# Will this change to a Trainium2 kernel pass its check?

The kernel runs 3 model parts in a row (lintf, moonenc, read2) on the 8 cores of one Trainium2 chip. It is written with Tile and Bass and kept as a source tree under src/, which a build step joins into one file. The check builds it, runs it in the instruction-level simulator with the race detector on, and compares the outputs with a reference. The source before the change passes.

## The change

~~~diff
--- a/src/common/arena.py
+++ b/src/common/arena.py
@@ -20,7 +20,7 @@
     "lintf.mix": (0, 1, 0),
     "lintf.project": (0, 1), "lintf.norm2": (2, 3),
     "lintf.up": (0, 1, 2, 3, 4, 5, 6, 7), "lintf.down": (0, 1, 2, 3),
-    "lintf.finish": 0, "lintf.rest": (1, 6),
+    "lintf.finish": 0, "lintf.rest": (1, 6), "lintf.totals": (6, 0),
     "moon.angles": 5, "moon.norm": (7, 5), "moon.k_q": (0, 2), "moon.v": (4, 5), "moon.heads": (3, 6),
     "moon.scores": (0, 1),
     "moon.rows": 4, "moon.by_token": 7, "moon.weights": (5, 6),
--- a/src/lintf/layer.py
+++ b/src/lintf/layer.py
@@ -41,7 +41,7 @@
     with exchange.open_(k, 2, t.part[1]) as cc:
         send_tiles(k, cc, t.part[1], t.yq)
 def total(k, t):
-    other.total(k, t)
+    return other.Total(k, t)
 def keep_rows(k, t):
     rows = k.nc.dram_tensor("y0_mine", [96, 1024], BF)
     for y0, cols in zip(t.y0, (slice(0, FIRST), slice(FIRST, WIDTH))):
--- a/src/lintf/rest.py
+++ b/src/lintf/rest.py
@@ -1,9 +1,9 @@
 from src.common.arena import PSUM
-from src.common.core import counts, touch, whole
+from src.common.core import counts
 from src.common.products import product
 from src.lintf import finish
 from src.lintf.config import FIRST, HALF, TILES
-BANKS = PSUM["lintf.rest"]
+BANKS, TOTALS = PSUM["lintf.rest"], PSUM["lintf.totals"]
 class Groups:
     def __init__(self, k, t, first, x=None):
         self.k, self.t, self.first, self.x, self.count = k, t, first, x, TILES
@@ -27,15 +27,20 @@
         done[(k.e3, self.count)] = [t.hidT, t.w_dn, *(t.yq[i] for i in sorted(tiles)), *(k.banks[b] for b in BANKS)]
         if self.x is not None:
             done[(k.e1, 1)] = [self.x, t.y0[0]]
-def total(k, t):
-    done = {}
-    with k.tc.tile_critical(name="lintf_rest", done=done):
-        touch(k.nc.vector, t.y0[1])
+class Total:
+    def __init__(self, k, t):
+        self.k, self.t = k, t
+    def fill(self):
         for h in range(2):
-            finish.total(k, t, 1, h, BANKS[h]).then_inc(k.mm, 1)
-            k.nc.vector.wait_ge(k.mm, h + 1)
-            finish.add(k, t, 1, h, BANKS[h]).then_inc(k.mm_d, 1)
-        counts(done, (k.mm, 2))
-        done[(k.mm_d, 2)] = [t.y0[1], t.part[1], t.res, k.const.ones, k.const.b_mdown, k.const.ident, *(k.banks[b] for b in BANKS)]
-        whole(done)
+            if h:
+                self.k.nc.tensor.wait_ge(self.k.mm_d, 1)
+            finish.total(self.k, self.t, 1, h, TOTALS[h]).then_inc(self.k.e0, 1)
+    def after(self):
+        for h in range(2):
+            self.k.nc.vector.wait_ge(self.k.e0, h + 1)
+            finish.add(self.k, self.t, 1, h, TOTALS[h]).then_inc(self.k.e1, 1)
+    def end(self, done):
+        k, t = self.k, self.t
+        counts(done, (k.e0, 2))
+        done[(k.e1, 2)] = [t.y0[1], t.part[1], t.res, k.const.ones, k.const.b_mdown, k.const.ident, *(k.banks[b] for b in TOTALS)]
 
--- a/src/moonenc/layer.py
+++ b/src/moonenc/layer.py
@@ -10,11 +10,19 @@
         enter.run(k, t, l, rows, beside)
         gain = exchange.scatter(cc, 0, t.got[:HEAD], t.out[:], "R e S n t -> S e R n t")
         exchange.arrived(cc, 0, gain, t.got)
-def attend_and_share(k, t, l, idle):
+def attend_and_share(k, t, l, idle, between=None):
+    if between:
+        attend.run(k, t, l, idle)
+        between()
+        with exchange.open_(k, 1, t.mixA) as cc:
+            share(k, t, cc)
+        return
     with exchange.open_(k, 1, t.mixA) as cc:
         attend.run(k, t, l, idle)
-        gain = exchange.scatter(cc, 0, t.mixA[:], t.mixT[:], "R e S t -> S e R t")
-        exchange.arrived(cc, 0, gain, t.mixA)
+        share(k, t, cc)
+def share(k, t, cc):
+    gain = exchange.scatter(cc, 0, t.mixA[:], t.mixT[:], "R e S t -> S e R t")
+    exchange.arrived(cc, 0, gain, t.mixA)
 def finish(k, t, l, idle, beside=None):
     tail.run(k, t, l, idle, beside)
 def round_rows(k, t):
--- a/src/read2/gate.py
+++ b/src/read2/gate.py
@@ -1,21 +1,22 @@
 from src.common.arena import PSUM
-from src.common import constants, flips, warm
+from src.common import constants, flips
 from src.common.core import Act, Alu, counts, touch, whole
 from src.common.products import product
 from src.read2 import roots
 from src.read2.config import HID, KT, rows_of
 class Fold:
-    def __init__(self, k, t):
-        self.k, self.t = k, t
-    def fill(self):
-        warm.inline(self.k, PSUM["idle"], 13)
+    def __init__(self, k, t, other):
+        self.k, self.t, self.other = k, t, other
+        self.fill = other.fill
     def after(self):
         k, t, gain = self.k, self.t, constants.column(self.k, "read2_g_m")
+        self.other.after()
         for kk in range(KT):
             n, w = rows_of(kk), t.w_gu[:, kk].rearrange("p j n -> p (j n)")
             put = k.nc.vector.tensor_scalar(w[:n], w[:n], gain[:n, kk:kk + 1], None, op0=Alu.mult)
         put.then_inc(k.e3, 1)
     def end(self, done):
+        self.other.end(done)
         done[(self.k.e3, 1)] = [self.t.w_gu, self.k.const.cols]
 def hidden(k, t):
     nc, ps = k.nc, k.banks[PSUM["read.gate"]]
--- a/src/read2/layer.py
+++ b/src/read2/layer.py
@@ -1,8 +1,8 @@
 from src.common import exchange
 from src.common.core import BF
 from src.read2 import enter, gate, gather, merge, readout
-def fold(k, t):
-    return gate.Fold(k, t)
+def fold(k, t, other):
+    return gate.Fold(k, t, other)
 def clear(k, t):
     merge.clear(k, t)
 def enter_and_share(k, t, x):
--- a/src/schedule.py
+++ b/src/schedule.py
@@ -45,14 +45,11 @@
     n = weights.run("load_table0", n, moonenc_plan.qkvo_loads(mt, ins, 1) + dn1 + tables[:2], pace=4)
     moonenc.enter_and_share(k, mt, 1, mt.x)
     table.run(k, rt, 0)
-    moonenc.attend_and_share(k, mt, 1, 4)
+    moonenc.attend_and_share(k, mt, 1, 4, lambda: lintf.share_rest(k, lt))
     table.run(k, rt, 1)
-    n = weights.run("load_read", n, read2_plan.mlp_loads(rt, ins), pace=5)
-    moonenc.finish(k, mt, 1, 0, read2.fold(k, rt))
-    lintf.share_rest(k, lt)
-    n = weights.run("load_table5", n, tables[5:])
+    n = weights.run("load_read", n, read2_plan.mlp_loads(rt, ins) + tables[5:], pace=5)
+    moonenc.finish(k, mt, 1, 0, read2.fold(k, rt, lintf.total(k, lt)))
     read2.enter_and_share(k, rt, mt.x)
-    lintf.total(k, lt)
     y0 = lintf.keep_rows(k, lt)
     read2.clear(k, rt)
     moonenc.round_rows(k, mt)
~~~

## Review

The change moves the lintf exchange and total into the moonenc phase. In what order does the schedule call the phases, and which tiles does each receive?

~~~text
$ cat -n src/schedule.py | sed -n '1,75p'
1	from src.common import constants, core, norms, own, stream
2	from src.lintf import fold
3	from src.lintf import layer as lintf
4	from src.lintf import plan as lintf_plan
5	from src.moonenc import layer as moonenc
6	from src.moonenc import plan as moonenc_plan
7	from src.read2 import layer as read2
8	from src.read2 import plan as read2_plan
9	from src.read2 import table
10	def run(tc, ins, outs):
11	    k = core.Core(tc)
12	    k.const, k.norm, k.own = constants.place(k), norms.place(k), own.place(k)
13	    lt, mt, rt = lintf_plan.place(k), moonenc_plan.place(k), read2_plan.place(k)
14	    with tc.manual_schedule():
15	        program(k, lt, mt, rt, ins, outs)
16	    k.close()
17	def program(k, lt, mt, rt, ins, outs):
18	    weights = stream.Stream(k)
19	    tables = read2_plan.table_loads(rt, ins)
20	    n = weights.run("load_first", 0, lintf_plan.first_loads(lt, ins), queues=lintf_plan.FIRST_QUEUES)
21	    norms.prepare(k)
22	    constants.prepare(k)
23	    fold.selectors(k, lt)
24	    own.prepare(k)
25	    small = constants.late_loads(k.const, ins) + moonenc_plan.angle_loads(mt, ins)
26	    n = weights.run("load_lintf", n, lintf_plan.later_loads(lt, ins) + moonenc_plan.qkvo_loads(mt, ins, 0) + small)
27	    lintf.attend_and_share(k, lt)
28	    constants.turn_late(k)
29	    lintf.fold_up(k, lt, 5)
30	    lintf.project_and_share(k, lt)
31	    moonenc.heads(k, mt)
32	    moonenc.tables(k, mt)
33	    (up0, dn0), (up1, dn1) = (moonenc_plan.mlp_loads(mt, ins, l) for l in range(2))
34	    n = weights.run("load_moon0", n, up0 + dn0 + tables[2:3], pace=1)
35	    lintf.expand_and_share(k, lt, 10)
36	    table.run(k, rt, 2)
37	    lintf.finish(k, lt)
38	    n = weights.run("load_table3", n, tables[3:5], pace=2)
39	    moonenc.enter_and_share(k, mt, 0, lt.y0[0], lintf.rest(k, lt, 0, mt.x))
40	    table.run(k, rt, 3)
41	    n = weights.run("load_moon1", n, up1, pace=3)
42	    moonenc.attend_and_share(k, mt, 0, 4)
43	    table.run(k, rt, 4)
44	    moonenc.finish(k, mt, 0, 0, lintf.rest(k, lt, 6))
45	    n = weights.run("load_table0", n, moonenc_plan.qkvo_loads(mt, ins, 1) + dn1 + tables[:2], pace=4)
46	    moonenc.enter_and_share(k, mt, 1, mt.x)
47	    table.run(k, rt, 0)
48	    moonenc.attend_and_share(k, mt, 1, 4)
49	    table.run(k, rt, 1)
50	    n = weights.run("load_read", n, read2_plan.mlp_loads(rt, ins), pace=5)
51	    moonenc.finish(k, mt, 1, 0, read2.fold(k, rt))
52	    lintf.share_rest(k, lt)
53	    n = weights.run("load_table5", n, tables[5:])
54	    read2.enter_and_share(k, rt, mt.x)
55	    lintf.total(k, lt)
56	    y0 = lintf.keep_rows(k, lt)
57	    read2.clear(k, rt)
58	    moonenc.round_rows(k, mt)
59	    read2.gate_and_share(k, rt)
60	    table.run(k, rt, 5)
61	    read2.sum_and_share(k, rt)
62	    halves = [(y0[:, 512 * c:512 * c + 512], outs[0][:, 512 * c:512 * c + 512]) for c in range(2)]
63	    read2.read_and_share(k, rt, halves, (mt.y1[:], outs[1]), 7)
64	    read2.finish(k, rt, outs[2], 30)
~~~

The schedule lines showed that share_rest and total stood after moonenc.finish of layer 1, and that the table5 load stood after share_rest. Which banks does each PSUM entry name, and how is SBUF placed?

~~~text
$ cat -n src/common/arena.py | sed -n '1,80p'
1	from concourse import mybir
2	BF, F32 = mybir.dt.bfloat16, mybir.dt.float32
3	SIZE = {BF: 2, F32: 4}
4	REGIONS = {
5	    "const": (0, 6400),
6	    "mail": (6400, 3392),
7	    "moon": (9792, 66560),
8	    "table": (76352, 55296),
9	    "flip": (131648, 55296),
10	    "live": (186944, 25888),
11	}
12	TOTAL = 212832
13	BANKS, PAIRED = 8, 4
14	PSUM = {
15	    "lintf.flip": (0, 1),
16	    "lintf.sums": (5, 6, 7, 5),
17	    "lintf.qkv": (2, 3), "lintf.heads": 5,
18	    "lintf.rows": 4,
19	    "lintf.scores": 6, "lintf.state": 7,
20	    "lintf.mix": (0, 1, 0),
21	    "lintf.project": (0, 1), "lintf.norm2": (2, 3),
22	    "lintf.up": (0, 1, 2, 3, 4, 5, 6, 7), "lintf.down": (0, 1, 2, 3),
23	    "lintf.finish": 0, "lintf.rest": (1, 6),
24	    "moon.angles": 5, "moon.norm": (7, 5), "moon.k_q": (0, 2), "moon.v": (4, 5), "moon.heads": (3, 6),
25	    "moon.scores": (0, 1),
26	    "moon.rows": 4, "moon.by_token": 7, "moon.weights": (5, 6),
27	    "moon.mix": (7, 0, 2),
28	    "moon.project": 0, "moon.up": (1, 2, 3), "moon.down": 4,
29	    "read.enter": 0, "read.gate": 0, "read.roots": (1, 5), "read.hid": 2, "read.down": (3, 4),
30	    "read.logits": (0, 1, 2, 3), "read.flip": (4, 5), "read.out": (6, 7), "read.merge": (0, 4),
31	    "table": (0, 1, 2, 3),
32	    "idle": 6,
33	}
34	class Arena:
35	    def __init__(self, nc):
36	        self.nc, self.base, self.placed = nc, -(-nc.sbuf_base // 32) * 32, {}
37	        self.slab = nc.sbuf_tensor("slab", [128, TOTAL // 4], F32)
38	        self.slab.__enter__()
39	    def close(self):
40	        self.slab.__exit__(None, None, None)
41	    def place(self, name, region, at, shape, dtype):
42	        first, size = REGIONS[region]
43	        need = SIZE[dtype]
44	        for n in shape[1:]:
45	            need *= n
46	        assert at % 32 == 0 and at + need <= size, f"{name}: {at} + {need} bytes in {region} ({size})"
47	        assert name not in self.placed, name
48	        self.placed[name] = self.nc.alloc_sbuf_tensor_at(name, list(shape), dtype, offset=self.base + first + at)
49	        return self.placed[name]
50	    def place_all(self, prefix, rows):
51	        out = type(prefix, (), {})()
52	        for name, region, at, shape, dtype in rows:
53	            setattr(out, name, self.place(f"{prefix}_{name}", region, at, shape, dtype))
54	        return out
~~~

The arena lines showed that moon.project and moon.norm use banks 0 and 7, 5, while the new lintf.totals uses 6 and 0, so bank 0 may be shared inside one critical block. Where does tail.run call end?

~~~text
$ cat -n src/moonenc/tail.py | sed -n '1,22p'
1	from src.common import norms, warm
2	from src.common.core import counts, touch, whole
3	from src.moonenc import mlp, outproj
4	from src.moonenc.plan import weight
5	def run(k, t, l, idle, beside=None):
6	    done, c, b = {}, k.const, k.banks
7	    with k.tc.tile_critical(name=f"moon_tail{l}", done=done):
8	        touch(k.nc.vector, t.x, t.h, t.hT)
9	        touch(k.nc.scalar, t.hT, t.gT)
10	        touch(k.nc.gpsimd, k.norm.root)
11	        warm.inline(k, 4, idle)
12	        outproj.run(k, t, l)
13	        mlp.run(k, t, l, beside)
14	        more = norms.finish(k, done, 1)
15	        counts(done, (k.flip, 2), (k.flip_a, 1), (k.flip_d, 1), (k.mm, 5), (k.mm_a, 3))
16	        done[(k.mm, 1)] = [weight(t, "w_o", l)]
17	        done[(k.mm_d, 2)] = [
18	            t.x, t.h, t.hT, t.mixA, t.gT, *(weight(t, n, l) for n in ("w_up", "w_dn", "b_dn")), c.ident, c.late_f, c.ones, *b, *more,
19	        ]
20	        if beside:
21	            beside.end(done)
22	        whole(done)
~~~

Which semaphores, banks and engines does the mlp of the moonenc tail use?

~~~text
$ cat -n src/moonenc/mlp.py | sed -n '1,36p'
1	from src.common.arena import PSUM
2	from src.common.core import Act, Alu
3	from src.common.products import product
4	from src.moonenc import norm
5	from src.moonenc.config import GROUPS, KP, KT, OWN, WIDTH
6	from src.moonenc.plan import weight
7	def up(k, t, l, g):
8	    w, (first, last) = weight(t, "w_up", l), GROUPS[g]
9	    for m in range(first, last):
10	        rows = [KP] * (KT - 1) + [KP + 1]
11	        steps = [(w[:rows[kk], kk, 128 * m:128 * m + 128], t.hT[:rows[kk], kk, :]) for kk in range(KT)]
12	        put = product(k, k.banks[PSUM["moon.up"][g]][:, OWN * (m - first):OWN * (m - first + 1)], steps)
13	    put.then_inc(k.mm, 1)
14	def gelu(k, t, g):
15	    first, last = GROUPS[g]
16	    k.nc.scalar.wait_ge(k.mm, 2 + g)
17	    k.nc.scalar.activation(t.gT[:, first:last, :].rearrange("p m t -> p (m t)"), k.banks[PSUM["moon.up"][g]][:, :OWN * (last - first)],
18	                           Act.Gelu_apprx_tanh).then_inc(k.mm_a, 1)
19	def run(k, t, l, beside):
20	    nc = k.nc
21	    norm.run(k, t, t.x[:], "moonenc_g_m", l, 0, 0, 0, 13, beside)
22	    norm.ready(k, 0, 0)
23	    nc.scalar.preload_act_table(Act.Gelu_apprx_tanh)
24	    for g in range(3):
25	        up(k, t, l, g)
26	        gelu(k, t, g)
27	    nc.scalar.preload_act_table(Act.Exp)
28	    out, w = k.banks[PSUM["moon.down"]][:OWN, :WIDTH], weight(t, "w_dn", l)
29	    nc.tensor.matmul(out, k.const.ones[:1, :OWN], weight(t, "b_dn", l)[:], start=True, stop=False)
30	    for g, (first, last) in enumerate(GROUPS):
31	        nc.tensor.wait_ge(k.mm_a, g + 1)
32	        for m in range(first, last):
33	            put = nc.tensor.matmul(out, t.gT[:, m, :], w[:, m, :], start=False, stop=m == 12)
34	    put.then_inc(k.mm, 1)
35	    nc.vector.wait_ge(k.mm, 5)
36	    nc.vector.tensor_tensor(t.x[:], out, t.x[:], op=Alu.add).then_inc(k.mm_d, 1)
~~~

Which semaphore counts do the products and the vector reads of the moonenc outproj use?

~~~text
$ cat -n src/moonenc/outproj.py | sed -n '1,12p'
1	from src.common.arena import PSUM
2	from src.common.core import Alu
3	from src.common.products import product
4	from src.moonenc.config import HEADS, OWN, WIDTH
5	from src.moonenc.plan import weight
6	def run(k, t, l):
7	    nc, w = k.nc, weight(t, "w_o", l)
8	    product(k, k.banks[PSUM["moon.project"]][:OWN, :WIDTH], [(t.mixA[:, h, :], w[:, h, :]) for h in range(HEADS)]).then_inc(k.mm, 1)
9	    nc.tensor.nop().then_inc(k.pace, 1)
10	    nc.vector.wait_ge(k.mm, 1)
11	    nc.vector.tensor_tensor(t.x[:], k.banks[PSUM["moon.project"]][:OWN, :WIDTH], t.x[:], op=Alu.add).then_inc(k.mm_d, 1)
12	    nc.vector.drain()
~~~

Which banks, counts and engines does the moonenc norm use?

~~~text
$ cat -n src/moonenc/norm.py | sed -n '1,30p'
1	from src.common.arena import PSUM
2	from src.common import constants, flips, norms, warm
3	from src.moonenc.config import EPS, KP, KT, OWN
4	BANKS = PSUM["moon.norm"]
5	def run(k, t, x, gain, l, flipped, left_a, left_d, idle, beside=None):
6	    nc = k.nc
7	    gains = constants.column(k, gain, 4 * l)
8	    norms.stats(k, 0, x, OWN, EPS)
9	    norms.shift(k, 0, OWN)
10	    norms.scale(k, 0, t.h[:], x, OWN, nc.vector)
11	    if beside:
12	        beside.fill()
13	    else:
14	        warm.inline(k, PSUM["idle"], idle)
15	    nc.tensor.wait_ge(k.scaled, 1)
16	    for g in range(2):
17	        nc.tensor.wait_ge((k.flip_a, k.flip_d)[g], (left_a, left_d)[g])
18	        blocks = [t.h[:, n::KT] for n in (2 * g, 2 * g + 1)]
19	        flips.flip(k, BANKS[g], blocks, OWN).then_inc(k.flip, 1)
20	        engine = (nc.scalar, nc.vector)[g]
21	        engine.wait_ge(k.flip, flipped + g + 1)
22	        for j in range(2):
23	            n = 2 * g + j
24	            put = flips.gain_out(engine, t.hT[:KP, n, :], k.half(BANKS[g])[:KP, j * OWN:(j + 1) * OWN], gains[:KP, n:n + 1])
25	        put.then_inc((k.flip_a, k.flip_d)[g], 1)
26	    if beside:
27	        beside.after()
28	def ready(k, left_a, left_d):
29	    k.nc.tensor.wait_ge(k.flip_a, left_a + 1)
30	    k.nc.tensor.wait_ge(k.flip_d, left_d + 1)
~~~

The new Total calls total and add of lintf/finish.py. Which tiles and engines do these two functions use?

~~~text
$ cat -n src/lintf/finish.py | sed -n '1,27p'
1	from src.common.arena import PSUM
2	from src.common.core import Alu, counts, touch, whole
3	from src.common.products import product, row_of_ones
4	from src.lintf.config import FIRST, HALF, OWN
5	BANK = PSUM["lintf.finish"]
6	def columns(c, h):
7	    if c == 0:
8	        return slice(0, FIRST), slice(0, FIRST)
9	    return slice(FIRST + HALF * h, FIRST + HALF * h + HALF), slice(HALF * h, HALF * h + HALF)
10	def total(k, t, c, h, bank):
11	    cols, mine = columns(c, h)
12	    parts = [(k.const.ident[:OWN, :OWN], t.part[c][:, r, mine]) for r in range(8)]
13	    return product(k, k.banks[bank][:OWN, :mine.stop - mine.start], [row_of_ones(k, OWN, k.const.b_mdown[:, cols]), *parts])
14	def add(k, t, c, h, bank):
15	    cols, mine = columns(c, h)
16	    return k.nc.vector.tensor_tensor(t.y0[c][:, mine], k.banks[bank][:OWN, :mine.stop - mine.start], t.res[:, cols], op=Alu.add)
17	def first(k, t):
18	    done = {}
19	    with k.tc.tile_critical(name="lintf_finish", done=done):
20	        touch(k.nc.vector, t.y0[0])
21	        total(k, t, 0, 0, BANK).then_inc(k.mm, 1)
22	        k.nc.tensor.nop().then_inc(k.pace, 1)
23	        k.nc.vector.wait_ge(k.mm, 1)
24	        add(k, t, 0, 0, BANK).then_inc(k.mm_d, 1)
25	        counts(done, (k.mm, 1))
26	        done[(k.mm_d, 1)] = [t.y0[0], t.part[0], t.res, k.const.ones, k.const.b_mdown, k.const.ident, k.banks[BANK]]
27	        whole(done)
~~~

The lines showed that Total.fill waits for mm_d at 1, which the add in outproj line 11 raises, before bank 0 is written, and that the change drops the touch of y0[1]. The hazards are the lost touch of y0[1], the reuse of bank 0 and the early arrival of part[1]. Where do the lintf tiles lie?

~~~text
$ cat -n src/lintf/plan.py | sed -n '1,59p'
1	from src.common.core import BF, F32
2	def place(k):
3	    t = k.arena.place_all("lintf", [
4	        *((f"x{i}", "table", 2048 * i, (128, 1024), BF) for i in range(6)),
5	        ("xT", "table", 12288, (128, 8, 768), BF),
6	        *((f"w_{n}", "table", 24576 + 2048 * j, (128, 8, 128), BF) for j, n in enumerate("qkv")),
7	        ("high", "table", 30720, (6, 384), BF),
8	        ("pairs", "table", 31488, (6, 384), BF),
9	        ("rows", "table", 32256, (6, 6, 128), BF),
10	        ("six", "table", 33792, (128, 6, 6), BF),
11	        ("b6", "table", 33888, (128, 8, 6), BF),
12	        ("sel", "table", 34016, (128, 12), BF), ("low", "table", 34048, (6, 1), F32), ("one", "table", 34080, (128, 1), F32),
13	        ("e", "table", 39936, (128, 3, 256), F32),
14	        ("w_g", "table", 43008, (128, 8, 3, 128), BF),
15	        ("qk", "table", 33792 + 320, (128, 3, 384), BF),
16	        ("g_row", "table", 36864, (1, 1024), BF), ("b_row", "table", 50688, (1, 1024), BF), ("b_qkv", "table", 52736, (1, 384), BF),
17	        ("state", "table", 53504, (128, 2, 65), BF),
18	        ("g_cols", "const", 1440, (128, 8), F32),
19	        ("w_o", "flip", 0, (128, 8, 1024), BF),
20	        ("w_up", "flip", 16384, (128, 8, 512), BF),
21	        ("b_up", "flip", 54272, (128, 4), F32),
22	        ("w_dn", "moon", 54912, (128, 4, 1024), BF),
23	        *((f"h2A{c}", "flip", 32768 + 3072 * c, (128, 8, 2, 96), BF) for c in range(4)),
24	        ("hidT", "table", 0, (128, 4, 6, 128), BF),
25	        ("part0", "flip", 0, (96, 8, 416), BF), ("part1", "moon", 0, (96, 8, 608), BF),
26	        ("sT", "live", 0, (128, 6, 2, 256), BF),
27	        ("qkT", "live", 6144, (128, 3, 768), BF),
28	        *((f"yp{i}", "live", 2048 * i, (128, 416), BF) for i in range(6)),
29	        *((f"yq{i}", "table", 46080 + 1216 * i, (128, 608), BF) for i in range(6)),
30	        ("va", "flip", 51200, (128, 6, 2, 65), BF),
31	        ("mix", "live", 13856, (128, 6, 128), BF),
32	        ("mixT", "mail", 0, (128, 8, 6, 16), BF),
33	        ("mixA", "mail", 1856, (128, 8, 96), BF),
34	        ("res", "live", 13856, (96, 1024), F32),
35	        *((f"h2T{c}", "mail", 384 * c, (128, 2, 96), BF) for c in range(4)),
36	        ("h2", "live", 19616, (96, 1024), BF),
37	        ("y0_0", "mail", 0, (96, 416), BF), ("y0_1", "moon", 9984, (96, 608), BF),
38	    ])
39	    t.x = [getattr(t, f"x{i}") for i in range(6)]
40	    t.w = [t.w_q, t.w_k, t.w_v]
41	    t.y0 = [t.y0_0, t.y0_1]
42	    t.h2A, t.h2T = [t.h2A0, t.h2A1, t.h2A2, t.h2A3], [t.h2T0, t.h2T1, t.h2T2, t.h2T3]
43	    t.yp, t.yq = ([getattr(t, f"{name}{i}") for i in range(6)] for name in ("yp", "yq"))
44	    t.part = [t.part0, t.part1]
45	    return t
46	def first_loads(t, ins):
47	    rows = [(t.g_row, t.g_row[:], ins["lintf_g_a"].rearrange("(o n) -> o n", o=1)), (t.b_row, t.b_row[:], ins["lintf_b_a"].rearrange("(o n) -> o n", o=1))]
48	    x = [(t.x[i], t.x[i][:], ins["lintf_x"][128 * i:128 * i + 128, :]) for i in range(6)]
49	    w = [(t.w[j], t.w[j][:], ins["lintf_w_" + n].rearrange("(p k) n -> p k n", p=128)) for j, n in enumerate("qkv")]
50	    own = [(t.b_qkv, t.b_qkv[:, 128 * j:128 * j + 128], ins["lintf_b_" + n].rearrange("(o n) -> o n", o=1)) for j, n in enumerate("qkv")]
51	    return [*rows, w[0], w[1], w[2], x[1], x[0], *own, *x[2:]]
52	FIRST_QUEUES = (0, 1, 0, 1, 0, 1) + 8 * (0,)
53	def later_loads(t, ins):
54	    loads = []
55	    for w, n, order, parts in ((t.w_o, "w_o", "(k p)", 4), (t.w_up, "w_mup", "(p k)", 2), (t.w_dn, "w_mdown", "(k p)", 2)):
56	        src = ins["lintf_" + n].rearrange(f"{order} n -> p k n", p=128)
57	        step = src.shape[1] // parts
58	        loads += [(w, w[:, c * step:(c + 1) * step, :], src[:, c * step:(c + 1) * step, :]) for c in range(parts)]
59	    return loads
~~~

Where do the moonenc tiles lie, compared with part[1] and y0[1]?

~~~text
$ cat -n src/moonenc/plan.py | sed -n '1,56p'
1	from src.common.core import BF, F32
2	from src.moonenc.config import KP
3	def place(k):
4	    rows = [(f"w_{n}{l}", "moon", 3328 * j, (KP, 4, 416), BF) for j, n in enumerate("qkv") for l in range(2)]
5	    rows += [(f"w_o{l}", "moon", 9984, (52, 8, 416), BF) for l in range(2)]
6	    for l in range(2):
7	        at = 16640 + 24960 * l
8	        rows += [
9	            (f"w_up{l}", "moon", at, (KP + 1, 4, 1664), BF),
10	            (f"w_dn{l}", "moon", at + 13312, (128, 13, 416), BF),
11	            (f"b_dn{l}", "moon", at + 24128, (1, 416), BF),
12	        ]
13	    return k.arena.place_all("moon", rows + [
14	        ("pT", "live", 0, (128, 4608), BF),
15	        ("turn", "live", 0, (96, 4, 8, 16, 2), F32),
16	        ("out", "live", 4096, (52, 8, 3, 96), BF),
17	        ("vB", "live", 4608, (52, 768), BF),
18	        ("gT", "live", 0, (128, 13, 96), BF),
19	        ("got", "live", 17952, (128, 8, 3, 96), BF),
20	        ("kB", "flip", 51200, (128, 768), BF),
21	        ("qB", "flip", 52736, (128, 768), BF),
22	        ("V", "flip", 54304, (128, 6, 53), BF),
23	        ("mix", "live", 9216, (128, 6, 52), BF),
24	        ("mixT", "live", 9856, (52, 8, 96), BF),
25	        ("hd_k", "live", 9216, (96, 8, 52), BF),
26	        ("hd_q", "live", 10048, (96, 8, 52), BF),
27	        ("mixA", "live", 11392, (52, 8, 96), BF),
28	        ("h", "live", 12928, (96, 416), BF),
29	        ("hT", "live", 24896, (128, 4, 96), BF),
30	        ("x", "live", 22848, (96, 416), F32),
31	        ("nm", "live", 24512, (128, 6), BF),
32	        ("inv", "live", 24544, (128, 6), F32),
33	        ("tab", "live", 24576, (96, 2, 16, 2), F32),
34	        ("raw", "live", 22848, (128, 6, 2, 16), BF),
35	        ("y1", "live", 12928, (96, 416), BF),
36	    ])
37	def weight(t, name, l):
38	    return getattr(t, f"{name}{l}")
39	def qkvo_loads(t, ins, l):
40	    out = []
41	    for n in "kqv":
42	        w = weight(t, f"w_{n}", l)
43	        out.append((w, w[:], ins[f"moonenc_w_{n}"][l].rearrange("(p k) n -> p k n", p=KP)))
44	    w = weight(t, "w_o", l)
45	    return out + [(w, w[:], ins["moonenc_w_o"][l].rearrange("(h e) n -> e h n", h=8))]
46	def mlp_loads(t, ins, l):
47	    up, dn, bd = (weight(t, n, l) for n in ("w_up", "w_dn", "b_dn"))
48	    return [
49	        (up, up[:KP], ins["moonenc_w_up"][l].rearrange("(p k) n -> p k n", p=KP)),
50	        (up, up[KP:, 3, :], ins["moonenc_b_up"][l].rearrange("(o n) -> o n", o=1)),
51	    ], [
52	        (dn, dn[:], ins["moonenc_w_down"][l].rearrange("(k p) n -> p k n", p=128)),
53	        (bd, bd[:], ins["moonenc_b_down"][l].rearrange("(o n) -> o n", o=1)),
54	    ]
55	def angle_loads(t, ins):
56	    return [(t.raw, t.raw[:, :, j, :], ins[n].rearrange("(i p) n -> p i n", p=128)) for j, n in enumerate(("moonenc_cos", "moonenc_sin"))]
~~~

The plan lines showed y0_1 and w_o1 both at moon offset 9984. The earlier lines showed no description of clobber_nop or of first accesses inside a critical block. Which docs lines describe tile_critical, its done dictionary and clobber_nop?

~~~text
$ grep -rnE 'tile_critical|clobber_nop|clobber' docs
(library or docs, not printed)
~~~

The docs grep pointed to 02-tile.md lines 118 to 180 for critical sections, done and clobber_nop. Which instruction waits for what inside a section with done?

~~~text
$ cat -n docs/trainium-docs/programming-models/02-tile.md | sed -n '112,190p'
(library or docs, not printed)
~~~

For a section with done=, 02-tile.md line 153 showed that Tile has a body instruction wait for prior work on the tensors it uses, and line 157 that the body's own wait_ge on a listed semaphore is raised by the count which that semaphore has at entry. Where are the layer 1 weights w_q, w_k and w_v, which share bytes with part1, read and listed as finished?

~~~text
$ grep -rnE 'weight\(|class|def run|done\[' src/moonenc/enter.py
10:    w = weight(t, ("w_k", "w_q")[n], l)
14:    w = weight(t, "w_v", l)
52:def run(k, t, l, rows, beside=None):
76:        done[(k.val_a, 2)] = [t.out, b[3], b[5], b[7]]
77:        done[(k.flip_d, 2)] = [
78:            t.out, rows, t.h, t.hd_k, t.hd_q, t.hT, t.tab, t.turn, weight(t, "w_k", l), weight(t, "w_q", l), weight(t, "w_v", l), c.ident, c.late_f, *b, *more,
~~~

enter.py line 78 lists w_q, w_k and w_v as finished, and mm_d rises in the moonenc tail at outproj line 11 and mlp line 36. Does the changed kernel pass?

## Verdict

1. The change sends yq into part1 after layer 1's attend, before the mixA exchange, runs the lintf total inside moon_tail1, and moves the table5 load into load_read.
2. part1 (moon 0, 8*608*2 = 9728 bytes) shares bytes with w_q, w_k, w_v; enter.py line 78 lists them as finished. arena.py line 48 places them all with alloc_sbuf_tensor_at under different names, and with done= Tile orders accesses to aliases placed so on shared bytes as if they overlapped in one tensor, in the code around a section and where that code meets the section (02-tile.md line 154). This hazard is closed.
3. y0_1 shares offset 9984 with w_o1, the heaviest risk since touch is gone. Vector waits for mm at 1 (outproj line 10) before it writes y0_1; earlier accesses get Tile's wait (02-tile.md line 153). This hazard is closed.
4. Bank 0: fill waits for mm_d at 1, raised by outproj line 11 after its read; mlp line 36 raises it next, at the tail's end. Flips use 7 and 5, up 1 to 3, down 4. This hazard is closed.

Forecast: passes.

## The check

~~~text
tile_stack_lintf_moonenc_read2.py: 48 modules, 2030 lines
Relative error of output 0 in the simulator: 2.978e-03
Relative error of output 1 in the simulator: 3.474e-03
Relative error of output 2 in the simulator: 1.018e-02
1 passed
~~~

## What the pass rests on

The check passed, so the answer passes was right. The wait for mm_d at 1 in Total.fill guards the reuse of bank 0, which the projection product also uses. What does the check report when this wait alone is gone?

Total.fill makes the tensor engine wait for mm_d at 1 before the second total goes to bank 0. The projection product of outproj.run lies in the same bank, and the vector engine reads it there in line 11, which raises mm_d. Tile adds no waits between instructions of one critical body. Without the wait the tensor engine may start the second total while that vector add still reads bank 0: the race detector should report a RaceCondition between the matmul's write and the add's read.

~~~diff
--- a/src/lintf/rest.py
+++ b/src/lintf/rest.py
@@ -32,8 +32,6 @@
         self.k, self.t = k, t
     def fill(self):
         for h in range(2):
-            if h:
-                self.k.nc.tensor.wait_ge(self.k.mm_d, 1)
             finish.total(self.k, self.t, 1, h, TOTALS[h]).then_inc(self.k.e0, 1)
     def after(self):
         for h in range(2):
~~~

The build should succeed and the simulator's race detector should stop with a PsumBankConflict on bank 0 (tensor pair0), between a matmul of the lintf total and the vector add of the projection in moon_tail1.

~~~text
tile_stack_lintf_moonenc_read2.py: 48 modules, 2028 lines
E   concourse.bass_interp.WorkerRaceCondition: Worker process crashed during simulation: 1 (exit code 1), 2 (exit code 1), 3 (exit code 1), 4 (exit code 1), 5 (exit code 1), 6 (exit code 1), 7 (exit code 1), 8 (exit code 1)
E   Worker 1 raised bass_rust.PsumBankConflict: PSUM bank conflict (core 0): PE WRITE(pair0) and the earlier DVE READ(pair0) both use PSUM bank 0, partitions 0-31, and nothing orders them: the earlier instruction is DVE instruction #177 and engine PE is only synchronized with DVE instructions through #176. Two engines may not access one 2048-byte PSUM bank within the same 32-partition quadrant at the same time, reads included and whether or not their bytes overlap (here partitions 0-95 on DVE and 0-95 on PE): the bank is one single-ported RAM per partition and the hardware does not arbitrate. On trn2 the NEFF runs to completion and NRT reports TRAINIUM_NC_ERROR_TYPE_PSUM_COLLISION (NRT_EXEC_COMPLETED_WITH_ERR, code 1004), a colliding read can return corrupted data and a colliding Activation or DVE write is mostly dropped; measured for every pairing of a PE write, an Activation read or write and a DVE read or write in one block, clean across quadrants and across banks. Order the two with a semaphore wait, or put them on different banks. (neuron-cc's scheduler fences such pairs, in a p
E   Prior Instruction I-2800 : DVE TensorTensor wait:S[flip_a]>=49 out=[dt.float32@timed_kernel/moon_x_202_set:[[416, 96], [1, 416]]] in=[dt.float32@pair0_set:[[1024, 96], [1, 416]], dt.float32@timed_kernel/moon_x_202_set:[[416, 96], [1, 416]]] op=AluOpType.add  update:S[mm_d]++1 layer=timed_kernel
E   Current Instruction I-2822 :  PE Matmult out=[dt.float32@pair0_set:[[1024, 96], [1, 304]]] in=[dt.bfloat16@timed_kernel/const_b_mdown_102_set+720:[[1024, 1], [1, 304]], dt.bfloat16@timed_kernel/const_ones_96_set:[[128, 1], [1, 96]]] start_tensor_calc=True stop_tensor_calc=False tile_size=(32, 128) tile_position=(0, 0)  layer=timed_kernel
E   Prior READ AP: PhysicalAccessPattern(ap=[[1024, 96], [1, 416]], offset=0, dtype=dt.float32, dynamic_ap_info=None, memref='pair0', memsetref='pair0_set', shape_register=None, bass_ap=None)
E   Current WRITE AP: PhysicalAccessPattern(ap=[[1024, 96], [1, 304]], offset=0, dtype=dt.float32, dynamic_ap_info=None, memref='pair0', memsetref='pair0_set', shape_register=None, bass_ap=None)
E   Prior Instruction Traceback:
E     File "test_sim_stack_lintf_moonenc_read2.py", line 1161, in test_tile_stack_lintf_moonenc_read2
E       _rtest()
E     File "test_sim_stack_lintf_moonenc_read2.py", line 867, in test_tile_stack_lintf_moonenc_read2
E       _ret = tile_stack_lintf_moonenc_read2_kernel(tc, ins, outs)
E     File "src/main.py:13, in tile_stack_lintf_moonenc_read2_kernel
E       schedule__run(tc, ins, outs)
E     File "src/schedule.py:15, in schedule__run
E       schedule__program(k, lt, mt, rt, ins, outs)
E     File "src/schedule.py:51, in schedule__program
E       moonenc_layer__finish(k, mt, 1, 0, read2_layer__fold(k, rt, lintf_layer__total(k, lt)))
E     File "src/moonenc/layer.py:27, in moonenc_layer__finish
E       moonenc_tail__run(k, t, l, idle, beside)
E     File "src/moonenc/tail.py:12, in moonenc_tail__run
E       moonenc_outproj__run(k, t, l)
E     File "src/moonenc/outproj.py:11, in moonenc_outproj__run
E       nc.vector.tensor_tensor(t.x[:], k.banks[common_arena__PSUM["moon.project"]][:moonenc_config__OWN, :moonenc_config__WIDTH], t.x[:], op=common_core__Alu.add).then_inc(k.mm_d, 1)
E   Current Instruction Traceback:
E     File "test_sim_stack_lintf_moonenc_read2.py", line 1161, in test_tile_stack_lintf_moonenc_read2
E       _rtest()
E     File "test_sim_stack_lintf_moonenc_read2.py", line 867, in test_tile_stack_lintf_moonenc_read2
E       _ret = tile_stack_lintf_moonenc_read2_kernel(tc, ins, outs)
E     File "src/main.py:13, in tile_stack_lintf_moonenc_read2_kernel
E       schedule__run(tc, ins, outs)
E     File "src/schedule.py:15, in schedule__run
E       schedule__program(k, lt, mt, rt, ins, outs)
E     File "src/schedule.py:51, in schedule__program
E       moonenc_layer__finish(k, mt, 1, 0, read2_layer__fold(k, rt, lintf_layer__total(k, lt)))
E     File "src/moonenc/layer.py:27, in moonenc_layer__finish
E       moonenc_tail__run(k, t, l, idle, beside)
E     File "src/moonenc/tail.py:13, in moonenc_tail__run
E       moonenc_mlp__run(k, t, l, beside)
E     File "src/moonenc/mlp.py:21, in moonenc_mlp__run
E       moonenc_norm__run(k, t, t.x[:], "moonenc_g_m", l, 0, 0, 0, 13, beside)
...
E       return common_products__product(k, k.banks[bank][:lintf_config__OWN, :mine.stop - mine.start], [common_products__row_of_ones(k, lintf_config__OWN, k.const.b_mdown[:, cols]), *parts])
E     File "src/common/products.py:3, in common_products__product
E       put = k.nc.tensor.matmul(out, lhsT, rhs, start=first and n == 0, stop=last and n == len(steps) - 1)
E   (The other workers' errors are in this exception's `raised`, and on stderr.)
1 failed
~~~

## Why

In `src/lintf/rest.py`, `Total.fill` places the second total in bank 0, which `moon.project` also uses. The tensor engine first waits for `mm_d` at 1, raised by the vector add in `src/moonenc/outproj.py` line 11 that reads that bank. The changed kernel passed; with this wait alone removed, the check failed with PsumBankConflict on bank 0, between that add's read and the total's matmul write, saying that nothing orders them. The runs do not isolate the other orders, such as those of `y0_1`, `part1`, `e0` and `e1`.

To carry away: in these runs, a total's matmul into the PSUM bank that an earlier vector add of the same critical body reads held behind a semaphore raised by that add, and failed when nothing ordered the two.

Read before the verdict: src/schedule.py:1-75, src/common/arena.py:1-80, src/moonenc/tail.py:1-22, src/moonenc/mlp.py:1-36, src/moonenc/outproj.py:1-12, src/moonenc/norm.py:1-30, src/lintf/finish.py:1-27, src/lintf/plan.py:1-59, src/moonenc/plan.py:1-56, docs/trainium-docs/programming-models/02-tile.md:112-190.
